# Will this change to a Trainium2 kernel pass its check?

The kernel runs 3 model parts in a row (electra, cnx2, lstm) on the 8 cores of one Trainium2 chip. It is written with Tile and Bass and kept as a source tree under src/, which a build step joins into one file. The check builds it, runs it in the instruction-level simulator with the race detector on, and compares the outputs with a reference. The source before the change passes.

## The change

~~~diff
--- a/src/common/map.py
+++ b/src/common/map.py
@@ -10,6 +10,7 @@
     kept = a.stack(weights, electra.KEPT + cnx2.MAIL + cnx2.KEPT)
     state = a.stack(kept, lstm.STATE)
     a.stack(kept + nbytes(*lstm.STATE[0][1:]), lstm.LAST)
+    a.stack(kept + sum(nbytes(*t[1:]) for t in lstm.STATE[0:3]) + 1024, electra.ROWS)
     bridge = a.stack(state, electra.CONSTS + electra.BRIDGE)
     work = max(a.stack(bridge, electra.FRONT), a.stack(bridge, electra.BACK), a.stack(state, cnx2.WORK))
     cweights = a.stack(work, cnx2.WEIGHTS)
--- a/src/electra/ffn.py
+++ b/src/electra/ffn.py
@@ -63,9 +63,9 @@
     spin(env, s, (3, 1), 2)
     marks = normalize(env, s, parts, "e_x1")
     s.dve.hold(nc.gpsimd, marks[-1])
-    m = pool(nc.gpsimd.tensor_tensor(out=a["e_y0"][:], in0=a["e_nx"][:], in1=vec[:, 4, :], op=Op.mult))
+    m = pool(nc.gpsimd.tensor_tensor(out=a["e_y0"][:], in0=a["e_nx"][:], in1=vec[:, 1, :], op=Op.mult))
     pool.hold(nc.gpsimd, m)
-    s.note("e_y0", (pool, pool(nc.gpsimd.tensor_tensor(out=a["e_y0"][:], in0=a["e_y0"][:], in1=vec[:, 5, :], op=Op.add))))
+    s.note("e_y0", (pool, pool(nc.gpsimd.tensor_tensor(out=a["e_y0"][:], in0=a["e_y0"][:], in1=vec[:, 2, :], op=Op.add))))
     s.done(pe, pe.n, "e_hid", "e_wdown")
     s.done(s.act, s.act.n, "e_hid", "e_mv")
     s.done(s.dve, s.dve.n, "e_t", "e_stats", "e_mv", "e_nx")
--- a/src/electra/layer.py
+++ b/src/electra/layer.py
@@ -1,5 +1,4 @@
 from src.cnx2 import prepare as cnx2
-from src.common.pe import spin
 from src.electra import attend, ffn, leave, loads, qkv, rows
 from src.lstm import prepare as lstm
 def run(env, s, small, behind_mix, by_pool):
@@ -11,12 +10,12 @@
     issue(s, loads.third(env) + behind_mix(), gate=s.board["e_mix_sent"][0])
     rows.between(env, s)
     groups(s, env.nc.gpsimd, *by_pool(0))
-    spin(env, s, (2, 0), 3)
     marks = rows.mix_out(env, s)
     hid = ffn.up(env, s, marks, lambda: cnx2.diagonals(env, s, 0, 3, 7))
     lstm.initial_rows(env, s)
     groups(s, env.nc.gpsimd, *by_pool(1))
     marks = ffn.down(env, s, hid)
+    groups(s, env.nc.gpsimd, *by_pool(2))
     leave.turn(env, s, marks)
     cnx2.cols(env, s, 1, (2, 0))
     lstm.initial(env, s, (2, 1))
--- a/src/electra/loads.py
+++ b/src/electra/loads.py
@@ -13,7 +13,7 @@
     return [env.ins[f"electra_{n}"] for n in ("g_a", "b_a", "g_m", "b_m")]
 def rows(env):
     a, ins = env.arena, env.ins
-    out = [Load("e_vec", a["e_vec"][:, i, :], ins[f"electra_{n}"].partition_broadcast(KEEP)) for i, n in enumerate(("b_o", "g_a", "b_a", "b_down", "g_m", "b_m"))]
+    out = [Load("e_rows", a["e_rows"][0:1, i, :], ins[f"electra_{n}"].unsqueeze(0)) for i, n in enumerate(("b_o", "g_a", "b_a", "b_down", "g_m", "b_m"))]
     return out + [Load("e_brow", a["e_brow"][0:1, :], ins["electra_b_up"].unsqueeze(0))]
 def second(env):
     a, ins = env.arena, env.ins
--- a/src/electra/plan.py
+++ b/src/electra/plan.py
@@ -7,7 +7,7 @@
 ]
 CONSTS = [
     ("e_bqk", (128, 1), BF16), ("e_bqk32", (128, 1), F32), ("e_bv", (64, 1), BF16), ("e_bv32", (64, 1), F32),
-    ("e_vec", (KEEP, 6, D), BF16),
+    ("e_vec", (KEEP, 3, D), BF16),
     ("e_res", (KEEP, D), BF16), ("e_stage", (16, 128), BF16), ("col_a", (128, 16), F32),
 ]
 BRIDGE = [
@@ -21,5 +21,6 @@
     ("e_t", (KEEP, D), F32), ("e_stats", (KEEP, 24), F32), ("e_nx", (KEEP, D), BF16),
     ("e_nT", (128, 4, KEEP), BF16), ("e_hid", (128, 16, KEEP), BF16),
 ]
+ROWS = [("e_rows", (1, 6, D), BF16)]
 KEPT = [("e_y0", (KEEP, D), BF16), ("e_y0all", (KEEP, HEADS, D), BF16)]
 
--- a/src/electra/rows.py
+++ b/src/electra/rows.py
@@ -8,12 +8,19 @@
 Act = mybir.ActivationFunctionType
 HALF = D // 2
 def between(env, s):
-    nc, a, vec, pool = env.nc, env.arena, env.arena["e_vec"], s.pool
+    nc, a, vec = env.nc, env.arena, env.arena["e_vec"]
     columns.turn(env, s, "e_stage", 16, (0, 1), "col_a")
     edge_masks(env, s)
-    env.stream.hold(nc.gpsimd, "e_vec")
-    pool(nc.gpsimd.tensor_tensor(out=a["e_bias"][:], in0=vec[:, 2, :], in1=vec[:, 3, :], op=Op.add))
-    s.done(pool, pool.n, "e_bias")
+    env.stream.hold(nc.tensor, "e_rows")
+    spread = (((1,), vec[:, 0, :]), ((2, 3), a["e_bias"][:]), ((4,), vec[:, 1, :]), ((5,), vec[:, 2, :]))
+    for (rows, out), bank in zip(spread, ((2, 0), (2, 1), (3, 0), (3, 1))):
+        ps = s.take(bank)[0:KEEP, :]
+        for i in rows:
+            mm = nc.tensor.matmul(ps, lhsT=a["ones"][0:1, 0:KEEP], rhs=a["e_rows"][0:1, i, :], start=i == rows[0], stop=i == rows[-1])
+        s.pe.hold(nc.scalar, s.pe(mm))
+        s.give(bank, s.act, s.act(nc.scalar.activation(out, ps, Act.Copy)))
+    s.note("e_vec", (s.act, s.act.n))
+    s.done(s.act, s.act.n, "e_vec", "e_bias")
     prepare.cols(env, s, 0, (0, 1))
     prepare.diagonals(env, s, 0, 0, 3)
 def normalize(env, s, parts, residual):
@@ -40,22 +47,23 @@
 def mix_out(env, s):
     nc, a, vec, x1, pe, pool = env.nc, env.arena, env.arena["e_vec"], env.arena["e_x1"], s.pe, s.pool
     parts = []
-    env.stream.hold(nc.tensor, "e_wo", "e_res", "e_vec")
+    env.stream.hold(nc.tensor, "e_wo", "e_res")
     bank = [s.take((0, half))[0:KEEP, 0:HALF] for half in range(2)]
     for half in range(2):
         cols = slice(HALF * half, HALF * half + HALF)
         nc.tensor.matmul(bank[half], lhsT=a["ident"][0:KEEP, 0:KEEP], rhs=a["e_res"][:, cols], start=True, stop=False)
-        nc.tensor.matmul(bank[half], lhsT=a["ident"][0:KEEP, 0:KEEP], rhs=vec[:, 0, cols], start=False, stop=False)
+        nc.tensor.matmul(bank[half], lhsT=a["ones"][0:1, 0:KEEP], rhs=a["e_rows"][0:1, 0, cols], start=False, stop=False)
     s.need(nc.tensor, "e_mixR")
     for half in range(2):
         for h in range(HEADS):
             mm = nc.tensor.matmul(bank[half], lhsT=a["e_mixR"][:, h, :], rhs=a["e_wo"][:, h, HALF * half:HALF * half + HALF], start=False, stop=h == HEADS - 1)
         parts.append((bank[half], pe(mm)))
     spin(env, s, (3, 1), 2)
-    s.done(pe, pe.n, "e_mixR", "e_wo", "e_res", "e_vec", "ident")
+    s.done(pe, pe.n, "e_mixR", "e_wo", "e_res", "e_rows", "ident")
     marks = normalize(env, s, parts, None)
     s.dve.hold(nc.gpsimd, marks[-1])
-    m = pool(nc.gpsimd.tensor_tensor(out=x1[:], in0=a["e_nx"][:], in1=vec[:, 1, :], op=Op.mult))
+    s.need(nc.gpsimd, "e_vec")
+    m = pool(nc.gpsimd.tensor_tensor(out=x1[:], in0=a["e_nx"][:], in1=vec[:, 0, :], op=Op.mult))
     pool.hold(nc.gpsimd, m)
     s.note("e_x1", (pool, pool(nc.gpsimd.tensor_tensor(out=x1[:], in0=x1[:], in1=a["e_bias"][:], op=Op.add))))
     return marks
--- a/src/schedule.py
+++ b/src/schedule.py
@@ -28,7 +28,7 @@
         w0, w1 = (cloads.weights(env, b) for b in range(2))
         electra.run(env, s, cloads.small(env, 0),
                     lambda: w0[0:1] + thin("sp", 0, 18) + lloads.initial(env),
-                    lambda i: ((lloads.state(env), cloads.small(env, 1)), (thin("pool", 18, 32),))[i])
+                    lambda i: ((lloads.state(env), cloads.small(env, 1)), (thin("pool", 18, 28),), (thin("pool", 28, 32),))[i])
         w_in, mlp = lloads.w_in(env), lloads.mlp(env)
         wo, up, md = mlp[0:8], mlp[8:16], mlp[16:19]
         pauses = [w0[1:] + wo[0:3], w1[0:1] + w_in[0:2] + up[0:2], w1[1:] + w_in[2:4], w_in[4:6] + wo[3:5], w_in[6:8] + wo[5:8] + up[2:4], [],
~~~

## Review

The diff places e_rows by a hand-made offset, kept plus the sizes of lstm.STATE[0:3] plus 1024, in src/common/map.py. This look reads that file whole: which other stacks cover those bytes?

~~~text
$ cat -n src/common/map.py | sed -n '1,60p'
1	from src.cnx2 import plan as cnx2
2	from src.common import constants
3	from src.common.arena import TOTAL, nbytes
4	from src.electra import plan as electra
5	from src.lstm import plan as lstm
6	def place(a):
7	    small = a.stack(0, constants.PLAN + cnx2.CONSTS + cnx2.SHARED + lstm.CONSTS)
8	    weights = a.stack(small, electra.WEIGHTS)
9	    assert a.stack(small, lstm.MLP + lstm.POST_ROWS) <= weights
10	    kept = a.stack(weights, electra.KEPT + cnx2.MAIL + cnx2.KEPT)
11	    state = a.stack(kept, lstm.STATE)
12	    a.stack(kept + nbytes(*lstm.STATE[0][1:]), lstm.LAST)
13	    bridge = a.stack(state, electra.CONSTS + electra.BRIDGE)
14	    work = max(a.stack(bridge, electra.FRONT), a.stack(bridge, electra.BACK), a.stack(state, cnx2.WORK))
15	    cweights = a.stack(work, cnx2.WEIGHTS)
16	    assert a.stack(work, lstm.POST) <= cweights
17	    end = a.stack(cweights, lstm.RECUR + lstm.STORED)
18	    assert end <= TOTAL
~~~

The printed file shows e_rows would lie inside the lstm.STATE region that starts at kept, which lstm.LAST also overlays from the first STATE tile's end. This look asks, following the names lstm.STATE and lstm.LAST: which tiles, shapes and sizes stand in those two lists, and what lies at 1024 bytes past the third tile?

~~~text
$ cat -n src/lstm/plan.py | sed -n '1,50p'
1	from src.common.arena import BF16, F32
2	from src.lstm.config import BATCH, H, MID, ROWS, SLOTS, STEPS, UNITS, V
3	RECUR = [("l_win", (128, SLOTS, 4, UNITS), BF16), ("l_wback", (128, SLOTS, 4, UNITS), BF16)]
4	MLP = [("l_wmup", (128, SLOTS, MID), BF16), ("l_wmdown", (128, 3, H), BF16), ("l_wo", (128, SLOTS, UNITS), BF16)]
5	CONSTS = [
6	    ("l_bin", (128, 4, UNITS), BF16), ("l_bo", (128, UNITS), BF16), ("l_bmd", (128, UNITS), BF16), ("l_stage", (27, 128), BF16),
7	    ("l_col", (128, 27), F32), ("l_colb", (128, 27), BF16), ("l_bmup", (128, 3), F32),
8	]
9	STATE = [
10	    ("l_h0", (BATCH, H), BF16), ("l_h0p", (BATCH, H), BF16), ("l_c0", (128, V), BF16), ("l_hT", (128, STEPS + 1, SLOTS * BATCH), BF16),
11	    ("l_if", (128, 2, 2 * V), F32), ("l_o", (128, 2, V), F32), ("l_gc", (128, 2 * V), F32), ("l_m", (128, 2 * V), F32), ("l_tc", (128, V), F32),
12	    ("l_h", (128, V), BF16), ("l_hs", (V, 2, 128), BF16),
13	]
14	POST_ROWS = [
15	    ("l_staged", (27, 128), BF16), ("l_y1r", (128, 3, 768), BF16), ("l_tr", (128, SLOTS, ROWS), BF16), ("l_X", (128, 2, SLOTS, ROWS), BF16), ("l_z", (128, 2, MID), BF16), ("l_sums", (128, MID), F32), ("l_zf", (128, MID), F32),
16	    ("l_hid", (128, 2, 3, ROWS), BF16), ("l_xT", (UNITS // 2, 2, 2, ROWS), BF16), ("l_xs", (128, 2, UNITS), BF16),
17	]
18	POST = [
19	    ("l_xres", (128, 2, UNITS), F32), ("l_xo", (128, 4, UNITS), F32),
20	    ("l_st", (128, 2, 6), F32), ("l_stall", (128, 2, 8, 6), F32), ("l_mv", (128, 2, 8), F32),
21	    ("l_psend", (128, 2, H), BF16), ("l_precv", (128, 4, 8, UNITS), BF16),
22	    ("l_own", (128, 2, UNITS), BF16), ("l_out2", (128, 8, UNITS), BF16),
23	]
24	LAST = [("l_out3", (BATCH, 8, UNITS), BF16)]
25	STORED = [(f"l_out{g}", (128, 8, UNITS), BF16) for g in range(2)]
~~~

STATE[0:3] is l_h0, l_h0p and l_c0, so e_rows begins 1024 bytes into l_hT, whose step slices are SLOTS times BATCH wide. This look asks for the constants BATCH, SLOTS, STEPS, H and V.

~~~text
$ grep -rnE '^(from|[A-Z_, ]+ ?=)|def nbytes|def stack|return .*(math|prod|size|// ?)|+\b(BATCH|SLOTS|STEPS|KEEP) =' src/lstm/config.py
1:STEPS, BATCH, H = 12, 32, 1536
2:UNITS, CT, V = 192, 4, 48
3:SLOTS = 12
4:XK = 6
5:MID = 384
6:TILES = (range(0, 4), range(4, 8), range(8, 11), range(11, 12))
7:ROWS = 128
8:EPS = 1e-5
10:    return 3 * (c % CT) + c // CT
~~~

SLOTS is 12 and BATCH is 32, so one l_hT step takes 12*32*2 = 768 bytes and e_rows starts inside step 1; D was not in those lines. This look asks, over the whole of src/: who touches l_hT, e_vec, e_bias and ones, and how is D defined?

~~~text
$ grep -rnE 'l_hT|e_vec|e_bias|"ones"|"l_c0"|def (nbytes|stack)|KEEP, |D, .*=|def (take|give|need|note|done|hold)\b|groups\(' src
src/electra/config.py:1:ROWS, D, HEADS, E, FF = 640, 512, 8, 64, 2048
src/electra/layer.py:13:    groups(s, env.nc.gpsimd, *by_pool(0))
src/electra/layer.py:18:    groups(s, env.nc.gpsimd, *by_pool(1))
src/electra/rows.py:11:    nc, a, vec, pool = env.nc, env.arena, env.arena["e_vec"], s.pool
src/electra/rows.py:14:    env.stream.hold(nc.gpsimd, "e_vec")
src/electra/rows.py:15:    pool(nc.gpsimd.tensor_tensor(out=a["e_bias"][:], in0=vec[:, 2, :], in1=vec[:, 3, :], op=Op.add))
src/electra/rows.py:16:    s.done(pool, pool.n, "e_bias")
src/electra/rows.py:41:    nc, a, vec, x1, pe, pool = env.nc, env.arena, env.arena["e_vec"], env.arena["e_x1"], s.pe, s.pool
src/electra/rows.py:43:    env.stream.hold(nc.tensor, "e_wo", "e_res", "e_vec")
src/electra/rows.py:44:    bank = [s.take((0, half))[0:KEEP, 0:HALF] for half in range(2)]
src/electra/rows.py:47:        nc.tensor.matmul(bank[half], lhsT=a["ident"][0:KEEP, 0:KEEP], rhs=a["e_res"][:, cols], start=True, stop=False)
src/electra/rows.py:48:        nc.tensor.matmul(bank[half], lhsT=a["ident"][0:KEEP, 0:KEEP], rhs=vec[:, 0, cols], start=False, stop=False)
src/electra/rows.py:55:    s.done(pe, pe.n, "e_mixR", "e_wo", "e_res", "e_vec", "ident")
src/electra/rows.py:60:    s.note("e_x1", (pool, pool(nc.gpsimd.tensor_tensor(out=x1[:], in0=x1[:], in1=a["e_bias"][:], op=Op.add))))
src/electra/plan.py:10:    ("e_vec", (KEEP, 6, D), BF16),
src/electra/plan.py:11:    ("e_res", (KEEP, D), BF16), ("e_stage", (16, 128), BF16), ("col_a", (128, 16), F32),
src/electra/plan.py:14:    ("e_mixT", (64, 648), BF16), ("e_mixR", (128, HEADS, KEEP), BF16), ("e_x1", (KEEP, D), F32), ("e_bias", (KEEP, D), F32), ("e_mv", (KEEP, 8), F32),
src/electra/plan.py:21:    ("e_t", (KEEP, D), F32), ("e_stats", (KEEP, 24), F32), ("e_nx", (KEEP, D), BF16),
src/electra/plan.py:24:KEPT = [("e_y0", (KEEP, D), BF16), ("e_y0all", (KEEP, HEADS, D), BF16)]
src/electra/leave.py:5:from src.electra.config import A_ROWS, B_ROWS, HALO, KEEP, WIN
src/electra/leave.py:44:    nc.sync.dma_start(out=y[0:256, :].rearrange("(r p) d -> p r d", p=A_ROWS), in_=al[WIN:KEEP, :, :])
src/electra/ffn.py:19:        m = pe(transpose(env, ps, a["e_nx"][:, 128 * k:128 * k + 128], ident[0:KEEP, 0:KEEP]))
src/electra/ffn.py:39:            nc.tensor.matmul(ps, lhsT=a["e_brow"][:, 128 * m:128 * m + 128], rhs=a["ones"][:, 0:KEEP], start=True, stop=False)
src/electra/ffn.py:53:    nc, a, vec, pe, pool = env.nc, env.arena, env.arena["e_vec"], s.pe, s.pool
src/electra/ffn.py:57:        ps = s.take((0, half))[0:KEEP, 0:HALF]
src/electra/ffn.py:72:    s.done(pool, pool.n, "e_vec", "e_bias", "e_x1", "e_nx", "e_y0")
src/electra/loads.py:3:from src.electra.config import A_ROWS, B_ROWS, HALO, KEEP, WIN
src/electra/loads.py:16:    out = [Load("e_vec", a["e_vec"][:, i, :], ins[f"electra_{n}"].partition_broadcast(KEEP)) for i, n in enumerate(("b_o", "g_a", "b_a", "b_down", "g_m", "b_m"))]
src/electra/loads.py:27:            Load("e_res", res[WIN:KEEP, :], x[bass.ds(pid * A_ROWS, A_ROWS), :])]
src/electra/attend.py:7:from src.electra.config import A_ROWS, B_ROWS, HALO, KEEP, ORDER, TILES, WIN
src/cnx2/conv.py:35:            mm = nc.tensor.matmul(total, lhsT=a["ones"][:], rhs=a["c_u"][:, k, :], start=k == 0, stop=k == KT - 1)
src/cnx2/conv.py:51:            mm = nc.tensor.matmul(squares, lhsT=a["ones"][:], rhs=a["c_sq"][:, k, :], start=k == 0, stop=k == KT - 1)
src/cnx2/ffn.py:10:    s.need(nc.tensor, f"c_wup{b}", "ones", "zeros")
src/schedule.py:17:    groups(s, nc.scalar, small[0:2], small[2:3], small[3:])
src/schedule.py:21:    groups(s, nc.gpsimd, eloads.residual(env), eloads.rows(env), columns.loads(env, "e_stage", eloads.vectors(env)))
src/common/arena.py:5:def nbytes(shape, dtype):
src/common/arena.py:17:    def stack(self, start, plan):
src/common/lines.py:9:    def hold(self, engine, mark):
src/common/lines.py:15:    def done(self, line, mark, *names):
src/common/lines.py:22:    def note(self, name, *marks):
(69 lines in all)
~~~

D is 512, so e_rows takes 6*512*2 = 6144 bytes; the 40-line cut hid the l_hT users, and of nbytes and stack the pattern printed the def lines alone. The diff also adds note, need and done marks; hold, done and note stand in src/common/lines.py. This look asks what each of them waits for and records.

~~~text
$ cat -n src/common/lines.py | sed -n '1,75p'
1	from contextlib import contextmanager
2	class Line:
3	    def __init__(self, tc, name, step=1, fresh=False):
4	        self.sem, self.step, self.n, self.name = tc.alloc_semaphore(name, fresh=fresh), step, 0, name
5	    def __call__(self, inst):
6	        inst.then_inc(self.sem, self.step)
7	        self.n += self.step
8	        return self.n
9	    def hold(self, engine, mark):
10	        engine.wait_ge(self.sem, mark)
11	class Section:
12	    def __init__(self, env, done):
13	        self.env, self.done_at, self.board, self.credit = env, done, {}, {}
14	        self.pe, self.act, self.dve, self.pool = env.lines
15	    def done(self, line, mark, *names):
16	        whole = [self.env.arena[n][:] if isinstance(n, str) else self.env.arena.pair_of(n) for n in names]
17	        self.done_at.setdefault((line.sem, mark), []).extend(whole)
18	    def close_lines(self):
19	        for line in (*self.env.lines, *self.env.transfers):
20	            if line.n:
21	                self.done_at.setdefault((line.sem, line.n), [])
22	    def note(self, name, *marks):
23	        self.board[name] = marks
24	    def need(self, engine, *names):
25	        for name in names:
26	            for line, mark in self.board[name]:
27	                line.hold(engine, mark)
28	    def meet(self, *engines):
29	        for engine in engines:
30	            for line in self.env.lines:
31	                line.hold(engine, line.n)
32	    def give(self, bank, line, mark):
33	        self.credit[bank] = (line, mark)
34	    def take(self, bank):
35	        if bank in self.credit:
36	            line, mark = self.credit.pop(bank)
37	            line.hold(self.env.nc.tensor, mark)
38	        return self.env.arena.banks[bank[0]][:, bank[1], :]
39	@contextmanager
40	def section(env, name):
41	    done = {}
42	    with env.tc.tile_critical(name=name, done=done):
43	        sec = Section(env, done)
44	        yield sec
45	        sec.close_lines()
~~~

The grep before named src/schedule.py:17 and :21 as the queue groups, with eloads.rows(env) on gpsimd in line 21. This look asks where e_rows is loaded, what stands ahead of it, and which calls come between that load and the recurrence.

~~~text
$ cat -n src/schedule.py | sed -n '1,60p'
1	from src.cnx2 import layer as cnx2
2	from src.cnx2 import loads as cloads
3	from src.common import columns, constants, exchange
4	from src.common.lines import section
5	from src.common.map import place
6	from src.electra import layer as electra
7	from src.electra import leave
8	from src.electra import loads as eloads
9	from src.lstm import layer as lstm
10	from src.lstm import loads as lloads
11	from src.lstm import rows as lrows
12	def start(env, s):
13	    nc, groups = env.nc, env.stream.issue_groups
14	    x, small = eloads.first(env)
15	    env.stream.issue(s, x)
16	    env.read_core_index("sp")
17	    groups(s, nc.scalar, small[0:2], small[2:3], small[3:])
18	    constants.build(env, s, 3072)
19	    exchange.hello(env, s)
20	    env.read_core_index("pool")
21	    groups(s, nc.gpsimd, eloads.residual(env), eloads.rows(env), columns.loads(env, "e_stage", eloads.vectors(env)))
22	def run(env):
23	    place(env.arena)
24	    constants.identity(env)
25	    with section(env, "main") as s:
26	        start(env, s)
27	        thin = lambda queue, a, b: lloads.w_back(env, queue)[a:b]
28	        w0, w1 = (cloads.weights(env, b) for b in range(2))
29	        electra.run(env, s, cloads.small(env, 0),
30	                    lambda: w0[0:1] + thin("sp", 0, 18) + lloads.initial(env),
31	                    lambda i: ((lloads.state(env), cloads.small(env, 1)), (thin("pool", 18, 32),))[i])
32	        w_in, mlp = lloads.w_in(env), lloads.mlp(env)
33	        wo, up, md = mlp[0:8], mlp[8:16], mlp[16:19]
34	        pauses = [w0[1:] + wo[0:3], w1[0:1] + w_in[0:2] + up[0:2], w1[1:] + w_in[2:4], w_in[4:6] + wo[3:5], w_in[6:8] + wo[5:8] + up[2:4], [],
35	                  up[4:6] + lloads.mlp_small(env), up[6:8], md[0:1], md[1:2], md[2:3]]
36	        cnx2.run(env, s, pauses)
37	        posts = lstm.run(env, s, pauses)
38	        banks = [b[:] for b in env.arena.banks]
39	        for line in (s.pe, s.act, s.dve):
40	            s.done(line, line.n, *banks)
41	    leave.store(env)
42	    lrows.store(env)
43	    for p in posts:
44	        p.store()
~~~

The e_rows load stands in start on gpsimd (schedule.py:21), before the electra, cnx2 and lstm runs, and lines.py shows take waiting on a bank's credit. The bytes 1024 to 7168 past l_c0 fall in l_hT if nothing is padded: who writes or reads l_hT, e_brow and constants?

~~~text
$ grep -rnE '\bhT\b|_hT"|l_h0p?"|"e_brow"|"ones|nbytes\(|def (stack|issue|issue_groups|pair_of)|memset|def spin|"e_res"|s\.give\(\(?[a-z(0-9]+.*\b[23]\b' src
src/electra/rows.py:38:        s.give((0, h), dve, marks[2 * h + 1])
src/electra/rows.py:43:    env.stream.hold(nc.tensor, "e_wo", "e_res", "e_vec")
src/electra/rows.py:47:        nc.tensor.matmul(bank[half], lhsT=a["ident"][0:KEEP, 0:KEEP], rhs=a["e_res"][:, cols], start=True, stop=False)
src/electra/rows.py:55:    s.done(pe, pe.n, "e_mixR", "e_wo", "e_res", "e_vec", "ident")
src/electra/plan.py:6:    ("e_brow", (128, 2048), BF16),
src/electra/plan.py:11:    ("e_res", (KEEP, D), BF16), ("e_stage", (16, 128), BF16), ("col_a", (128, 16), F32),
src/electra/ffn.py:32:    env.stream.hold(nc.tensor, "e_brow")
src/electra/ffn.py:39:            nc.tensor.matmul(ps, lhsT=a["e_brow"][:, 128 * m:128 * m + 128], rhs=a["ones"][:, 0:KEEP], start=True, stop=False)
src/electra/ffn.py:48:    s.done(pe, pe.n, "e_wup", "e_brow", "e_nT")
src/electra/loads.py:17:    return out + [Load("e_brow", a["e_brow"][0:1, :], ins["electra_b_up"].unsqueeze(0))]
src/electra/loads.py:24:    x, res, pid = env.ins["electra_x"], env.arena["e_res"], env.pid["pool"]
src/electra/loads.py:25:    return [Load("e_res", res[0:WIN - HALO, :], x[bass.ds(pid * B_ROWS + 253, WIN - HALO), :]),
src/electra/loads.py:26:            Load("e_res", res[WIN - HALO:WIN, :], x[bass.ds((pid * B_ROWS + 304) % 640, HALO), :]),
src/electra/loads.py:27:            Load("e_res", res[WIN:KEEP, :], x[bass.ds(pid * A_ROWS, A_ROWS), :])]
src/electra/attend.py:14:    nc.gpsimd.memset(mix[:, 0:HALO], 0.0)
src/electra/attend.py:15:    zeros = pool(nc.gpsimd.memset(mix[:, A_AT - HALO - 2:A_AT], 0.0))
src/electra/attend.py:33:            s.give((n % 2, i), act, expd[n])
src/electra/qkv.py:40:        s.give((2, i), act, act(nc.scalar.activation(a["e_kT"][0:64, cols], a.banks[2][64:128, i, 0:width], Act.Identity, bias=a["e_bqk32"][64:128, :])))
src/electra/qkv.py:58:    s.give((3, 0), dve, m)
src/cnx2/response.py:30:    s.give((3, 1), dve, m)
src/cnx2/conv.py:35:            mm = nc.tensor.matmul(total, lhsT=a["ones"][:], rhs=a["c_u"][:, k, :], start=k == 0, stop=k == KT - 1)
src/cnx2/conv.py:40:    s.give((2, 1), dve, m)
src/cnx2/conv.py:51:            mm = nc.tensor.matmul(squares, lhsT=a["ones"][:], rhs=a["c_sq"][:, k, :], start=k == 0, stop=k == KT - 1)
src/cnx2/conv.py:55:    s.give((2, 0), act, m)
src/cnx2/finish.py:33:            s.give((3, h), dve, marks[h])
src/cnx2/finish.py:42:        s.give((3, h), dve, m)
src/cnx2/ffn.py:10:    s.need(nc.tensor, f"c_wup{b}", "ones", "zeros")
src/cnx2/ffn.py:63:        s.give((k // 2, k % 2), *evac[k])
src/common/arena.py:5:def nbytes(shape, dtype):
src/common/arena.py:17:    def stack(self, start, plan):
src/common/arena.py:21:            start += nbytes(shape, dtype)
src/common/arena.py:26:    def pair_of(self, ap):
src/common/stream.py:10:    def issue(self, s, loads, gate=None):
src/common/stream.py:20:    def issue_groups(self, s, eng, *groups):
src/common/constants.py:4:    ("ident", (128, 128), BF16), ("ones", (128, 128), BF16), ("mean32", (128, 128), F32), ("part", (128, 32), BF16), ("zeros", (128, 512), BF16),
src/common/constants.py:11:    values = (("ones", 1.0), ("zeros", 0.0), ("part", 1 / 128), ("mean32", 1 / hid), ("eps5", 1e-5), ("eps6", 1e-6), ("tiny", 1e-30))
src/common/constants.py:13:        s.note(name, (s.dve, s.dve(nc.vector.memset(a[name][:], value))))
src/common/constants.py:14:    s.dve(nc.vector.memset(a["half"][:, 0:2], -0.5))
src/common/constants.py:15:    s.note("half", (s.dve, s.dve(nc.vector.memset(a["half"][:, 2:4], 0.5))))
src/common/constants.py:17:        m = s.dve(nc.vector.memset(a[name][64:128], 0.0))
(73 lines in all)
~~~

Constants.py:13 shows ones filled with 1.0 by DVE; the l_hT users and nbytes's rounding were again cut off or not printed. The diff's matmuls in rows.between take banks (2,0) to (3,1) and mix_out spins on (3,1). This look asks: which lines in src/ touch l_hT, take a bank, or spin?

~~~text
$ grep -rnE 'l_hT|\.take\(|spin\(|\.banks\[' src
src/electra/layer.py:14:    spin(env, s, (2, 0), 3)
src/electra/rows.py:32:    spin(env, s, (3, 1), 2)
src/electra/rows.py:44:    bank = [s.take((0, half))[0:KEEP, 0:HALF] for half in range(2)]
src/electra/rows.py:54:    spin(env, s, (3, 1), 2)
src/electra/leave.py:11:        ps = s.take(bank)[:, 0:WIN]
src/electra/leave.py:14:        spin(env, s, (3, 1), 0 if k < 3 else 3)
src/electra/ffn.py:17:        ps = s.take(bank)[:, 0:KEEP]
src/electra/ffn.py:20:        spin(env, s, (3, 1), 0 if k < 3 else 3)
src/electra/ffn.py:35:        bank = s.take(BANKS[g])
src/electra/ffn.py:57:        ps = s.take((0, half))[0:KEEP, 0:HALF]
src/electra/ffn.py:63:    spin(env, s, (3, 1), 2)
src/electra/attend.py:20:            ps = s.take((n % 2, i))
src/electra/attend.py:25:        peaked[n] = dve(nc.vector.tensor_reduce(out=a["e_max"][:, n:n + 1], in_=a.banks[n % 2][:, :, 0:320], axis=mybir.AxisListType.XY, op=Op.max, negate=True))
src/electra/attend.py:30:        expd[n] = act(nc.scalar.activation(a["e_p"][:, n % 2, :].rearrange("p (i c) -> p i c", i=2), a.banks[n % 2][:, :, 0:320], Act.Exp,
src/electra/attend.py:41:        ps = s.take(bank)
src/electra/attend.py:53:        mx = s.take(bank)[0:64, 0:128]
src/electra/attend.py:60:        mx = a.banks[3][0:64, n % 2, 0:128]
src/electra/qkv.py:14:        ps = s.take(bank)
src/electra/qkv.py:29:        qk, v = a.banks[2][:, t // 4, 128 * (t % 4):128 * (t % 4) + 128], a.banks[3][:, 0, 64 * t:64 * t + 64]
src/electra/qkv.py:38:        m = dve(nc.vector.tensor_scalar(out=a["e_qT"][0:64, cols], in0=a.banks[2][0:64, i, 0:width], scalar1=a["e_bqk32"][0:64, :], scalar2=0.125, op0=Op.add, op1=Op.mult))
src/electra/qkv.py:40:        s.give((2, i), act, act(nc.scalar.activation(a["e_kT"][0:64, cols], a.banks[2][64:128, i, 0:width], Act.Identity, bias=a["e_bqk32"][64:128, :])))
src/electra/qkv.py:57:    m = dve(nc.vector.tensor_copy(out=a["e_v"][:], in_=a.banks[3][:, 0, 0:320].rearrange("p (t e) -> p t e", t=TILES)))
src/cnx2/layer.py:20:        spin(env, s, (1, 0), 3)
src/cnx2/layer.py:22:        spin(env, s, (1, 0), 2)
src/cnx2/layer.py:26:        spin(env, s, (3, 0), 2)
src/cnx2/layer.py:28:        spin(env, s, (3, 0), 2)
src/cnx2/layer.py:36:        spin(env, s, (3, 1), 3)
src/cnx2/response.py:21:    bank, den, sc, hid = s.take((3, 1)), a["c_den"], a["c_scale"], a["c_hid"]
src/cnx2/response.py:27:    spin(env, s, (3, 0), 1)
src/cnx2/conv.py:13:        ps = s.take((0, h))[:, PAD:PAD + HALF]
src/cnx2/conv.py:24:    us = [a.banks[0][:, h, PAD:PAD + HALF].rearrange("p (k t) -> p k t", k=HK) for h in range(2)]
src/cnx2/conv.py:30:    spin(env, s, (1, 0), 1)
src/cnx2/conv.py:31:    total = s.take((2, 1))[:, PAD:PAD + OWN]
src/cnx2/conv.py:37:    spin(env, s, (1, 0), 1)
src/cnx2/conv.py:42:    squares = s.take((2, 0))[:, PAD:PAD + OWN]
src/cnx2/finish.py:23:        bank = s.take((3, h))
src/cnx2/ffn.py:12:        zero(env, s.take((k // 2, k % 2)))
src/cnx2/ffn.py:13:    ps = [s.take(bank)[:, PAD:PAD + POS] for bank in UP]
src/cnx2/ffn.py:41:    ps = [s.take((k // 2, k % 2)) for k in range(KT)]
src/common/lines.py:38:        return self.env.arena.banks[bank[0]][:, bank[1], :]
(77 lines in all)
~~~

The l_hT users in lstm were again beyond the cut; take and spin sites printed for electra and cnx2. The tile l_hT (lstm/plan.py:10) that e_rows overlays is the hidden state over STEPS, so the recurrence writes its later slices. This look asks who writes l_hT in src/lstm/recur.py, locally or from another core, and on what wait.

~~~text
$ cat -n src/lstm/recur.py | sed -n '1,80p'
1	from concourse import mybir
2	from concourse.alu_op_type import AluOpType as Op
3	from src.common.arena import BF16
4	from src.common.exchange import Mail
5	from src.lstm.config import BATCH, CT, SLOTS, V, XK, weight_slot
6	Act = mybir.ActivationFunctionType
7	G = 4 * V
8	class Recurrence:
9	    def __init__(self, env, s):
10	        self.env, self.s, self.mails = env, s, [Mail(env, f"l_h{i}", renew=True) for i in range(2)]
11	        self.arrived, self.updated = {}, {}
12	    def bank(self, i):
13	        return self.env.arena.banks[0][:, i % 2, 0:G]
14	    def gates(self, i, lhs, w, slots, start=False, stop=False):
15	        ps = self.bank(i)
16	        for c in slots:
17	            for j in range(CT):
18	                mm = self.env.nc.tensor.matmul(ps[BATCH * j:BATCH * j + BATCH, :].rearrange("p (g v) -> p g v", g=4), lhsT=lhs(c),
19	                                               rhs=w(c)[:, :, V * j:V * j + V], start=start and c == 0, stop=stop and c == slots[-1])
20	        return mm
21	    def bias(self, i):
22	        a = self.env.arena
23	        self.s.take((0, i % 2))
24	        return self.gates(i, lambda c: a["part"][:], lambda c: a["l_bin"][:], [0], start=True)
25	    def gates_x(self, i, slots, stop=False):
26	        a = self.env.arena
27	        return self.gates(i, lambda c: a["y1t"][:, c % XK, BATCH * i:BATCH * i + BATCH], lambda c: a["l_win"][:, c, :, :], slots, stop=stop)
28	    def gates_h(self, i, stop=True):
29	        a, nc = self.env.arena, self.env.nc
30	        if i in self.arrived:
31	            self.mails[(i - 1) % 2].arrived.hold(nc.tensor, self.arrived[i])
32	        mm = self.gates(i, lambda c: a["l_hT"][:, i, BATCH * c:BATCH * c + BATCH], lambda c: a["l_wback"][:, weight_slot(c), :, :], range(SLOTS), stop=stop)
33	        self.ready = self.s.pe(mm) if stop else None
34	    def cell(self, i):
35	        s, nc, a = self.s, self.env.nc, self.env.arena
36	        ps, gc, m2 = self.bank(i), a["l_gc"], a["l_m"]
37	        iff, o = a["l_if"][:, i % 2, :], a["l_o"][:, i % 2, :]
38	        s.pe.hold(nc.scalar, self.ready)
39	        s.act(nc.scalar.activation(gc[:, 0:V], ps[:, 2 * V:3 * V], Act.Tanh))
40	        m = s.act(nc.scalar.activation(iff, ps[:, 0:2 * V], Act.Sigmoid))
41	        s.act.hold(nc.vector, m)
42	        p = s.dve(nc.vector.tensor_tensor(out=m2[:], in0=iff, in1=gc[:], op=Op.mult))
43	        s.give((0, i % 2), s.act, s.act(nc.scalar.activation(o, ps[:, 3 * V:4 * V], Act.Sigmoid)))
44	        s.dve.hold(nc.vector, p)
45	        u = s.dve(nc.vector.tensor_tensor(out=gc[:, V:2 * V], in0=m2[:, 0:V], in1=m2[:, V:2 * V], op=Op.add))
46	        s.dve.hold(nc.scalar, u)
47	        t = s.act(nc.scalar.activation(a["l_tc"][:], gc[:, V:2 * V], Act.Tanh))
48	        s.act.hold(nc.vector, t)
49	        self.updated[i] = s.dve(nc.vector.tensor_tensor(out=a["l_h"][:], in0=o, in1=a["l_tc"][:], op=Op.mult))
50	    def share(self, i):
51	        env, s, nc, a = self.env, self.s, self.env.nc, self.env.arena
52	        pt, hs, mail = s.take((1, i % 2)).bitcast(BF16)[0:V, 0:128], a["l_hs"][:, i % 2, :], self.mails[i % 2]
53	        s.dve.hold(nc.tensor, self.updated[i])
54	        m = s.pe(nc.tensor.transpose(pt, a["l_h"][:], a["ident"][:]))
55	        s.pe.hold(nc.vector, m)
56	        mail.sent.hold(nc.vector, mail.sent.n)
57	        m = s.dve(nc.vector.tensor_copy(out=hs, in_=pt))
58	        s.give((1, i % 2), s.dve, m)
59	        s.dve.hold(nc.gpsimd, m)
60	        self.copied = m
61	        dst = a["l_hT"][:, i + 1, :].rearrange("p (k f) -> p k f", k=3)
62	        self.arrived[i + 1] = mail.send(env, dst, hs, "repeat", "R (k q) f -> S (q R) k f", k=3, q=16)
63	    def close(self):
64	        s = self.s
65	        s.done(s.pe, s.pe.n, "l_hT", "l_wback", "l_win", "y1t", "l_bin", "part", "l_h")
66	        s.done(s.act, s.act.n, "l_if", "l_o", "l_gc", "l_tc")
67	        s.done(s.dve, s.dve.n, "l_if", "l_o", "l_gc", "l_m", "l_tc", "l_h", "l_hs")
68	        for mail in self.mails:
69	            mail.close(s, ["l_hT"], ["l_hs"])
~~~

The recurrence writes l_hT step i+1 by share's mail to the cores (recur.py:61-62), after cell i, and reads it at line 32. The earlier grep showed attend.py:53 taking a bank and :60 using bank 3 before rows.between takes (2,0) to (3,1): are those banks given back with a credit on their last reader?

~~~text
$ cat -n src/electra/attend.py | sed -n '10,85p'
10	def run(env, s):
11	    nc, a, ident, mix = env.nc, env.arena, env.arena["ident"], env.arena["e_mixT"]
12	    pe, act, dve, pool = s.pe, s.act, s.dve, s.pool
13	    mail = Mail(env, "e_mix")
14	    nc.gpsimd.memset(mix[:, 0:HALO], 0.0)
15	    zeros = pool(nc.gpsimd.memset(mix[:, A_AT - HALO - 2:A_AT], 0.0))
16	    scored, peaked, expd, normed, turned, copied, mixed, kept = ({} for _ in range(8))
17	    def scores(n):
18	        t = ORDER[n]
19	        for i in range(2):
20	            ps = s.take((n % 2, i))
21	            mm = nc.tensor.matmul(ps[:, 0:320], lhsT=a["e_qT"][:, 128 * t:128 * t + 128], rhs=a["e_kT"][:, 320 * i:320 * i + 320], start=True, stop=True)
22	        scored[n] = pe(mm)
23	    def peak(n):
24	        pe.hold(nc.vector, scored[n])
25	        peaked[n] = dve(nc.vector.tensor_reduce(out=a["e_max"][:, n:n + 1], in_=a.banks[n % 2][:, :, 0:320], axis=mybir.AxisListType.XY, op=Op.max, negate=True))
26	    def soften(n):
27	        dve.hold(nc.scalar, peaked[n])
28	        if n >= 2:
29	            pe.hold(nc.scalar, turned[n - 2])
30	        expd[n] = act(nc.scalar.activation(a["e_p"][:, n % 2, :].rearrange("p (i c) -> p i c", i=2), a.banks[n % 2][:, :, 0:320], Act.Exp,
31	                                           bias=a["e_max"][:, n:n + 1], accum_out=a["e_sum"][:, n:n + 1]))
32	        for i in range(2):
33	            s.give((n % 2, i), act, expd[n])
34	    def normalize(n):
35	        p, total = a["e_p"][:, n % 2, :], a["e_sum"][:, n:n + 1]
36	        act.hold(nc.vector, expd[n])
37	        dve.hold(nc.vector, dve(nc.vector.reciprocal(total, total)))
38	        normed[n] = dve(nc.vector.tensor_scalar_mul(p, p, total))
39	    def turn(n):
40	        p, pt, bank = a["e_p"][:, n % 2, :], a["e_pT"][:, n % 2, :, :], (2, n % 2)
41	        ps = s.take(bank)
42	        dve.hold(nc.tensor, normed[n])
43	        for k in range(TILES):
44	            mm = nc.tensor.transpose(ps.bitcast(BF16)[:, 128 * k:128 * k + 128], p[:, 128 * k:128 * k + 128], ident[:])
45	        turned[n] = pe(mm)
46	        pe.hold(nc.scalar, turned[n])
47	        if n >= 2:
48	            pe.hold(nc.scalar, mixed[n - 2])
49	        copied[n] = act(nc.scalar.activation(pt, ps.bitcast(BF16)[:, 0:640].rearrange("p (k c) -> p k c", k=TILES), Act.Copy))
50	        s.give(bank, act, copied[n])
51	    def combine(n):
52	        pt, bank = a["e_pT"][:, n % 2, :, :], (3, n % 2)
53	        mx = s.take(bank)[0:64, 0:128]
54	        act.hold(nc.tensor, copied[n])
55	        for k in range(TILES):
56	            mm = nc.tensor.matmul(mx, lhsT=a["e_v"][:, k, :], rhs=pt[:, k, :], start=k == 0, stop=k == TILES - 1)
57	        mixed[n] = pe(mm)
58	    def keep(n):
59	        t, bank = ORDER[n], (3, n % 2)
60	        mx = a.banks[3][0:64, n % 2, 0:128]
61	        pe.hold(nc.vector, mixed[n])
62	        at = HALO + 128 * (t - 2) if t >= 2 else A_AT + 128 * t
63	        kept[n] = dve(nc.vector.tensor_scalar(out=mix[:, at:at + 128], in0=mx, scalar1=a["e_bv32"][:], scalar2=None, op0=Op.add))
64	        s.give(bank, dve, kept[n])
65	    s.need(nc.tensor, "e_qk", "e_v", "e_pad")
66	    scores(0)
67	    scores(1)
68	    peak(0)
69	    soften(0)
70	    peak(1)
71	    for n in range(TILES + 2):
72	        if n + 1 < TILES:
73	            soften(n + 1)
74	        if n + 2 < TILES:
75	            scores(n + 2)
76	        if n < TILES:
77	            normalize(n)
78	            turn(n)
79	        if n + 2 < TILES:
80	            peak(n + 2)
81	        if n >= 2:
82	            keep(n - 2)
83	        if 0 < n <= TILES:
84	            combine(n - 1)
85	        if n == 4:
~~~

Attend.py:50 and :64 give banks 2 and 3 back with ACT and DVE marks, and :42 holds PE on a DVE mark. Open: a peer's l_hT mail (recur.py:62) against mix_out's read of e_rows, spin's handling of (3,1), and WORK. Which mails does each stage send and await?

~~~text
$ grep -rnE 'Mail\(|\.send\(|arrived|def spin|credit|WORK|"c_diag|lstm\.run|run\(env, s|share\(|y1t"|e_vec"\]\[|l_hT' src
src/electra/layer.py:5:def run(env, s, small, behind_mix, by_pool):
src/electra/layer.py:9:    qkv.run(env, s)
src/electra/layer.py:10:    attend.run(env, s)
src/electra/leave.py:32:        self.env, self.mail, self.i = env, Mail(env, "e_y0"), 0
src/electra/leave.py:37:        self.mail.send(self.env, a["e_y0all"][:, :, cols], a["e_y0"][:, cols], "repeat", "R p f -> S p R f")
src/electra/loads.py:16:    out = [Load("e_vec", a["e_vec"][:, i, :], ins[f"electra_{n}"].partition_broadcast(KEEP)) for i, n in enumerate(("b_o", "g_a", "b_a", "b_down", "g_m", "b_m"))]
src/electra/attend.py:10:def run(env, s):
src/electra/attend.py:13:    mail = Mail(env, "e_mix")
src/electra/attend.py:88:            mail.send(env, a["e_mixR"][0:64, :, 0:WIN], windows(mix[:], 0, B_ROWS, 8, WIN), "rearrange", "R e S t -> S e R t")
src/electra/attend.py:90:    b = mail.send(env, a["e_mixR"][0:64, :, WIN:KEEP], windows(mix[:], A_AT, A_ROWS, 8, A_ROWS), "rearrange", "R e S t -> S e R t")
src/electra/attend.py:92:    s.note("e_mixR", (mail.arrived, b))
src/electra/qkv.py:7:def run(env, s):
src/cnx2/layer.py:4:def run(env, s, loads):
src/cnx2/layer.py:5:    h_mail, y_mail = ([Mail(env, f"c_{n}{h}", renew=h == 1) for h in range(2)] for n in "hy")
src/cnx2/layer.py:6:    z_mail = Mail(env, "c_z", renew=True)
src/cnx2/layer.py:12:        conv.share(env, s, h_mail)
src/cnx2/layer.py:24:        response.share(env, s, b, z_mail)
src/cnx2/layer.py:40:        m = h_mail[h].send(env, env.arena["y1all"][:, h, :, :], env.arena["c_y1"][:, h, :], "repeat", "R p f -> S p R f")
src/cnx2/layer.py:41:        s.note(f"y1all{h}", (h_mail[h].arrived, m))
src/cnx2/response.py:7:def share(env, s, b, mail):
src/cnx2/response.py:10:    s.note("c_sizes", (mail.arrived, mail.send(env, a["c_sizes"][:], a["c_ssq"][:, 0:MT], "repeat", "R p f -> S p R f")))
src/cnx2/plan.py:8:WORK = [
src/cnx2/plan.py:17:KEPT = [("c_y1", (128, 2, HK * OWN), BF16), ("y1all", (128, 2, 8, HK * OWN), BF16), ("y1t", (128, KT, POS), BF16)]
src/cnx2/conv.py:11:    s.need(nc.tensor, "c_xb", f"c_diag{b}")
src/cnx2/conv.py:16:                mm = nc.tensor.matmul(ps[:, OWN * i:OWN * i + OWN], lhsT=a[f"c_diag{b}"][:, KT * j + HK * h + i, :],
src/cnx2/conv.py:19:    s.done(s.pe, s.pe.n, f"c_diag{b}", "c_xb")
src/cnx2/conv.py:66:def share(env, s, mails):
src/cnx2/conv.py:69:        m = mails[h].send(env, env.arena[f"c_hall{h}"][:], env.arena[f"c_h{h}"][:], "repeat", "R p f -> S p R f")
src/cnx2/conv.py:70:        s.note(f"c_hall{h}", (mails[h].arrived, m))
src/cnx2/ffn.py:68:            arrived = mail[h].send(env, a["c_recv"][:, h, :, :], a["c_send"][:, h, :, :].rearrange("p s f -> p (s f)"), "rearrange", "R p (S f) -> S p R f")
src/cnx2/ffn.py:69:            s.note(f"c_recv{h}", (mail[h].arrived, arrived))
src/cnx2/prepare.py:14:        m = s.dve(nc.vector.tensor_tensor(out=a[f"c_diag{b}"][:, KT * j:KT * j + KT, :], in0=repeat(a["ident"][:], KT),
src/cnx2/prepare.py:16:    s.note(f"c_diag{b}", (s.dve, m))
src/cnx2/prepare.py:17:    s.done(s.dve, m, f"c_diag{b}", f"c_colb{b}", "ident")
src/schedule.py:29:        electra.run(env, s, cloads.small(env, 0),
src/schedule.py:36:        cnx2.run(env, s, pauses)
src/schedule.py:37:        posts = lstm.run(env, s, pauses)
src/common/lines.py:13:        self.env, self.done_at, self.board, self.credit = env, done, {}, {}
src/common/lines.py:33:        self.credit[bank] = (line, mark)
src/common/lines.py:35:        if bank in self.credit:
(89 lines in all)
~~~

The lines showed c_h and c_ssq broadcasts and the y1all broadcast (cnx2/layer.py:40) before lstm.run (schedule.py:37), but neither spin's body nor WORK's tiles. This look asks: does spin take (3,1)'s credit before writing, and is c_diag, written in rows.between, in WORK, which now lies against shifted electra tiles?

~~~text
$ grep -rnE 'f?"c_[^)]*\([^)]*\), (BF16|F32)|^(WORK|WEIGHTS|SHARED|CONSTS|MAIL|BRIDGE) =|def spin|env\.nc\.tensor\.matmul|, bank, |for _ in range|s\.take\(bank\)( |$)' src
src/electra/plan.py:3:WEIGHTS = [
src/electra/plan.py:8:CONSTS = [
src/electra/plan.py:13:BRIDGE = [
src/electra/attend.py:16:    scored, peaked, expd, normed, turned, copied, mixed, kept = ({} for _ in range(8))
src/electra/attend.py:41:        ps = s.take(bank)
src/electra/qkv.py:14:        ps = s.take(bank)
src/cnx2/plan.py:3:WEIGHTS = [(f"c_{n}{b}", s, BF16) for b in range(2) for n, s in (
src/cnx2/plan.py:5:CONSTS = [(f"c_{n}{b}", s, d) for b in range(2) for n, s, d in (
src/cnx2/plan.py:7:SHARED = [("c_xb", (128, KT, WIN), BF16)]
src/cnx2/plan.py:8:WORK = [
src/cnx2/plan.py:9:    ("c_x", (128, KT, WIN), F32), ("c_u", (128, KT, OWN), BF16), ("c_sq", (128, KT, OWN), BF16), ("c_c", (128, KT, OWN), F32),
src/cnx2/plan.py:10:    ("c_mean", (128, OWN), F32), ("c_std", (128, OWN), F32), ("c_rstd", (128, OWN), F32),
src/cnx2/plan.py:11:    ("c_h0", (128, HK * OWN), BF16), ("c_h1", (128, HK * OWN), BF16), ("c_hid", (128, MT, POS), BF16), ("c_junk", (128, MT, POS), BF16),
src/cnx2/plan.py:12:    ("c_ssq", (128, 4), F32), ("c_size", (128, 3), F32), ("c_sizes", (128, 8, 3), F32), ("c_gs", (128, 4), F32), ("c_den", (128, 4), F32),
src/cnx2/plan.py:13:    ("c_scale", (128, 4), F32), ("c_junk2", (128, 24), F32),
src/cnx2/plan.py:14:    ("c_send", (128, 2, 8, HK * WIN), BF16), ("c_recv", (128, 2, 8, HK * WIN), BF16),
src/cnx2/plan.py:16:MAIL = [("c_hall0", (128, 8, HK * OWN), BF16), ("c_hall1", (128, 8, HK * OWN), BF16)]
src/cnx2/plan.py:17:KEPT = [("c_y1", (128, 2, HK * OWN), BF16), ("y1all", (128, 2, 8, HK * OWN), BF16), ("y1t", (128, KT, POS), BF16)]
src/cnx2/prepare.py:7:    columns.turn(env, s, f"c_stage{b}", COLS, bank, f"c_col{b}", f"c_colb{b}")
src/common/lines.py:32:    def give(self, bank, line, mark):
src/common/columns.py:10:def turn(env, s, stage, rows, bank, f32, bf16=None):
src/common/fold.py:3:    nc, ps = env.nc, s.take(bank)
src/common/pe.py:3:    return env.nc.tensor.matmul(bank, lhsT=a["ones"][:], rhs=a["zeros"][:], start=True, stop=True)
src/common/pe.py:4:def spin(env, s, bank, n):
src/common/pe.py:5:    a, ps = env.arena, s.take(bank)
src/common/pe.py:6:    for _ in range(n):
src/common/pe.py:8:            env.nc.tensor.matmul(ps[32 * j:32 * j + 32, :], lhsT=a["ones"][:, 0:32], rhs=a["zeros"][:], start=True, stop=True)
src/common/pe.py:10:    return env.nc.tensor.matmul(out, lhsT=src, rhs=ident, start=True, stop=True)
src/lstm/recur.py:18:                mm = self.env.nc.tensor.matmul(ps[BATCH * j:BATCH * j + BATCH, :].rearrange("p (g v) -> p g v", g=4), lhsT=lhs(c),
src/lstm/layer.py:74:    for _ in range(QUARTERS.get(i, 0)):
src/lstm/plan.py:5:CONSTS = [
src/lstm/prepare.py:57:    ps = (s.take(bank) if ks[0] == 0 else a.banks[bank[0]][:, bank[1], :])[:, 0:MID]
src/lstm/post.py:124:        ps = (s.take(bank) if ks[0] == 0 else a.banks[bank[0]][:, bank[1], :])[0:r, 0:MID]
~~~

The lines answered the question: spin takes the bank's credit (pe.py:5), and no c_diag stands in the printed WORK lines (cnx2/plan.py:9-14). Line 15 was not printed. Still open: the bodies of stream.py, arena.py, lstm/prepare.py and leave.turn. Does the changed kernel pass the check?

## Verdict

1. Six e_vec rows, formerly broadcast by DMA, become e_rows on partition 0. PE spreads rows 1 to 5 with ones (1.0, constants.py:11 and :13) and ACT copies the results; row 0 is added by a ones matmul in mix_out's own sums. The new indices match the loads order, and the bias sums rows 2 and 3.
2. Memory: e_rows starts 1024 bytes into l_hT (lstm/plan.py:10). A step is 12*32*2 = 768 bytes, l_hT 13*768 = 9984, and e_rows ends at 1024+6*512*2 = 7168. It misses step 0 and l_if, and reaches from within step 1 into step 9. LAST is 8*192*2 = 3072 bytes, the size of l_h0p, so it stays clear.
3. The weightiest risk is a peer's mail into step 1 (recur.py:61-62) during mix_out's e_rows read. It follows cell 0, whose gates read y1t (recur.py:27); y1all comes from all cores (cnx2/layer.py:40). That y1t waits for y1all is likely, not read.
4. Banks: attend.py:50 and :64 give credits, the new takes wait on them, and spin takes (3,1) (pe.py:5). attend.py:42 puts PE behind DVE's memset of ones.
5. The gpsimd reads of e_vec and e_bias wait on the last ACT mark.
6. BRIDGE and BACK shift by 3*512*2 = 3072 bytes under WORK. Its writers likely follow e_y0; this stays open, as do stream.hold and the split of thin. Both weigh little.

Forecast: passes.

## The check

~~~text
tile_stack_electra_cnx2_lstm.py: 41 modules, 1708 lines
Relative error of output 0 in the simulator: 4.166e-03
Relative error of output 1 in the simulator: 5.172e-03
Relative error of output 2 in the simulator: 6.088e-03
1 passed
~~~

## What the pass rests on

The check passed, with relative errors of 4.166e-03 to 6.088e-03; a pass does not close the stream.hold left open. The diff's first wait is that hold on e_rows in rows.between. This look asks how src/common/stream.py counts loads: does the e_rows hold wait on its own semaphore, or one that other holds of PE also reach?

~~~text
$ cat -n src/common/stream.py | sed -n '1,50p'
1	RING = 16
2	LOADED = 16
3	class Load:
4	    def __init__(self, name, dst, src):
5	        self.name, self.dst, self.src = name, dst, src
6	class Stream:
7	    def __init__(self, env):
8	        self.env, self.at, self.own, self.here = env, 0, 0, {}
9	        self.ring = [env.tc.alloc_semaphore(f"load{i}") for i in range(RING)]
10	    def issue(self, s, loads, gate=None):
11	        eng = self.env.nc.sync
12	        if gate and loads:
13	            gate[0].hold(eng, gate[1])
14	        for load in loads:
15	            slot, turn = self.at % RING, self.at // RING
16	            self.at += 1
17	            if turn:
18	                eng.wait_ge(self.ring[slot], LOADED * turn)
19	            self.start(s, eng, load, self.ring[slot], LOADED * (turn + 1))
20	    def issue_groups(self, s, eng, *groups):
21	        for group in groups:
22	            self.own += 1
23	            sem = self.env.tc.alloc_semaphore(f"own{self.own}")
24	            for load in group:
25	                self.start(s, eng, load, sem, LOADED * len(group))
26	    def start(self, s, eng, load, sem, count):
27	        eng.dma_start(out=load.dst, in_=load.src).then_inc(sem, LOADED)
28	        self.here.setdefault(load.name, []).append((sem, count))
29	        s.done_at.setdefault((sem, count), []).append(self.env.arena[load.name][:])
30	    def hold(self, engine, *names, first=None):
31	        for name in names:
32	            last = {sem.num: (sem, count) for sem, count in self.here[name][:first]}
33	            for sem, count in last.values():
34	                engine.wait_ge(sem, count)
~~~

Other new waits of the diff in src/electra/rows.py are PE's holds on bank credits in the new takes, the ACT hold on PE and the gpsimd need of e_vec. This look asks of the changed file: what do PE, ACT and DVE wait for in between, normalize and mix_out?

~~~text
$ cat -n src/electra/rows.py | sed -n '1,72p'
1	from concourse import mybir
2	from concourse.alu_op_type import AluOpType as Op
3	from src.cnx2 import prepare
4	from src.common import columns, norm
5	from src.common.constants import edge_masks
6	from src.common.pe import spin
7	from src.electra.config import D, EPS, HEADS, KEEP
8	Act = mybir.ActivationFunctionType
9	HALF = D // 2
10	def between(env, s):
11	    nc, a, vec = env.nc, env.arena, env.arena["e_vec"]
12	    columns.turn(env, s, "e_stage", 16, (0, 1), "col_a")
13	    edge_masks(env, s)
14	    env.stream.hold(nc.tensor, "e_rows")
15	    spread = (((1,), vec[:, 0, :]), ((2, 3), a["e_bias"][:]), ((4,), vec[:, 1, :]), ((5,), vec[:, 2, :]))
16	    for (rows, out), bank in zip(spread, ((2, 0), (2, 1), (3, 0), (3, 1))):
17	        ps = s.take(bank)[0:KEEP, :]
18	        for i in rows:
19	            mm = nc.tensor.matmul(ps, lhsT=a["ones"][0:1, 0:KEEP], rhs=a["e_rows"][0:1, i, :], start=i == rows[0], stop=i == rows[-1])
20	        s.pe.hold(nc.scalar, s.pe(mm))
21	        s.give(bank, s.act, s.act(nc.scalar.activation(out, ps, Act.Copy)))
22	    s.note("e_vec", (s.act, s.act.n))
23	    s.done(s.act, s.act.n, "e_vec", "e_bias")
24	    prepare.cols(env, s, 0, (0, 1))
25	    prepare.diagonals(env, s, 0, 0, 3)
26	def normalize(env, s, parts, residual):
27	    nc, a, t, nx, dve = env.nc, env.arena, env.arena["e_t"], env.arena["e_nx"], s.dve
28	    for h in range(2):
29	        cols, src = slice(HALF * h, HALF * h + HALF), parts[h][0]
30	        s.pe.hold(nc.vector, parts[h][1])
31	        if residual:
32	            s.need(nc.vector, residual)
33	            m = dve(nc.vector.tensor_tensor(out=t[:, cols], in0=src, in1=a["e_x1"][:, cols], op=Op.add))
34	            s.give((0, h), dve, m)
35	            dve.hold(nc.vector, m)
36	            src = t[:, cols]
37	        m = norm.row_chunk_stats(env, s, a["e_stats"], h, src)
38	    dve.hold(nc.tensor, m)
39	    spin(env, s, (3, 1), 2)
40	    m = norm.row_scale(env, s, a["e_stats"], 2, a["e_mv"][:], EPS)
41	    dve.hold(nc.vector, m)
42	    src = lambda k: t[:, 128 * k:128 * k + 128] if residual else parts[k // 2][0][:, 128 * (k % 2):128 * (k % 2) + 128]
43	    marks = [norm.row_normal(env, s, nx[:, 128 * k:128 * k + 128], src(k), a["e_mv"]) for k in range(4)]
44	    for h in range(0 if residual else 2):
45	        s.give((0, h), dve, marks[2 * h + 1])
46	    return marks
47	def mix_out(env, s):
48	    nc, a, vec, x1, pe, pool = env.nc, env.arena, env.arena["e_vec"], env.arena["e_x1"], s.pe, s.pool
49	    parts = []
50	    env.stream.hold(nc.tensor, "e_wo", "e_res")
51	    bank = [s.take((0, half))[0:KEEP, 0:HALF] for half in range(2)]
52	    for half in range(2):
53	        cols = slice(HALF * half, HALF * half + HALF)
54	        nc.tensor.matmul(bank[half], lhsT=a["ident"][0:KEEP, 0:KEEP], rhs=a["e_res"][:, cols], start=True, stop=False)
55	        nc.tensor.matmul(bank[half], lhsT=a["ones"][0:1, 0:KEEP], rhs=a["e_rows"][0:1, 0, cols], start=False, stop=False)
56	    s.need(nc.tensor, "e_mixR")
57	    for half in range(2):
58	        for h in range(HEADS):
59	            mm = nc.tensor.matmul(bank[half], lhsT=a["e_mixR"][:, h, :], rhs=a["e_wo"][:, h, HALF * half:HALF * half + HALF], start=False, stop=h == HEADS - 1)
60	        parts.append((bank[half], pe(mm)))
61	    spin(env, s, (3, 1), 2)
62	    s.done(pe, pe.n, "e_mixR", "e_wo", "e_res", "e_rows", "ident")
63	    marks = normalize(env, s, parts, None)
64	    s.dve.hold(nc.gpsimd, marks[-1])
65	    s.need(nc.gpsimd, "e_vec")
66	    m = pool(nc.gpsimd.tensor_tensor(out=x1[:], in0=a["e_nx"][:], in1=vec[:, 0, :], op=Op.mult))
67	    pool.hold(nc.gpsimd, m)
68	    s.note("e_x1", (pool, pool(nc.gpsimd.tensor_tensor(out=x1[:], in0=x1[:], in1=a["e_bias"][:], op=Op.add))))
69	    return marks
~~~

The hunk in rows.py puts columns.turn on e_stage and edge_masks ahead of the e_rows hold on PE, and e_stage is loaded behind e_rows in schedule.py:21. This look asks: which hold does columns.turn place on PE, and on which engine does it evacuate its bank?

~~~text
$ cat -n src/common/columns.py | sed -n '1,40p'
1	from src.common.arena import BF16
2	from src.common.stream import Load
3	def loads(env, stage, vectors):
4	    row, out = 0, []
5	    for v in vectors:
6	        n = v.shape[0] // 128
7	        out.append(Load(stage, env.arena[stage][row:row + n, :], v.rearrange("(n c) -> n c", c=128)))
8	        row += n
9	    return out
10	def turn(env, s, stage, rows, bank, f32, bf16=None):
11	    nc, a = env.nc, env.arena
12	    ps = s.take(bank).bitcast(BF16)[:, 0:rows]
13	    if stage in env.stream.here:
14	        env.stream.hold(nc.tensor, stage)
15	    m = s.pe(nc.tensor.transpose(ps, a[stage][0:rows, :], a["ident"][0:rows, 0:rows]))
16	    s.pe.hold(nc.vector, m)
17	    for name in (f32, bf16) if bf16 else (f32,):
18	        m = s.dve(nc.vector.tensor_copy(out=a[name][:, 0:rows], in_=ps))
19	        s.note(name, (s.dve, m))
20	    s.give(bank, s.dve, m)
21	    s.done(s.pe, s.pe.n, stage, "ident", a.banks[bank[0]][:])
22	    s.done(s.dve, m, f32, *([bf16] if bf16 else []), a.banks[bank[0]][:])
23	    s.dve.hold(nc.vector, m)
~~~

Stream.py:20-34 shows one own semaphore per group, so the e_rows hold waits for its group's load count; rows.py:14 holds PE on it. The offset in map.py instead keeps e_rows clear of l_h0, l_h0p and l_c0. This look asks: which loads and steps in src/lstm write or read those three and l_hT?

~~~text
$ grep -rnE 'l_h0|l_c0|l_hT|def (state|initial|initial_rows|w_back)' src/lstm
src/lstm/recur.py:32:        mm = self.gates(i, lambda c: a["l_hT"][:, i, BATCH * c:BATCH * c + BATCH], lambda c: a["l_wback"][:, weight_slot(c), :, :], range(SLOTS), stop=stop)
src/lstm/recur.py:61:        dst = a["l_hT"][:, i + 1, :].rearrange("p (k f) -> p k f", k=3)
src/lstm/recur.py:65:        s.done(s.pe, s.pe.n, "l_hT", "l_wback", "l_win", "y1t", "l_bin", "part", "l_h")
src/lstm/recur.py:69:            mail.close(s, ["l_hT"], ["l_hs"])
src/lstm/plan.py:10:    ("l_h0", (BATCH, H), BF16), ("l_h0p", (BATCH, H), BF16), ("l_c0", (128, V), BF16), ("l_hT", (128, STEPS + 1, SLOTS * BATCH), BF16),
src/lstm/prepare.py:7:def initial_rows(env, s):
src/lstm/prepare.py:9:    env.stream.hold(nc.gpsimd, "l_h0")
src/lstm/prepare.py:10:    h0 = a["l_h0p"][:].rearrange("b (s c) -> b s c", s=SLOTS)
src/lstm/prepare.py:11:    m = s.pool(nc.gpsimd.tensor_copy(out=h0.rearrange("b s (q r) -> b s q r", r=8), in_=a["l_h0"][:].rearrange("b (r s q) -> b s q r", r=8, q=16)))
src/lstm/prepare.py:12:    s.note("l_h0p", (s.pool, m))
src/lstm/prepare.py:13:    s.done(s.pool, m, "l_h0", "l_h0p")
src/lstm/prepare.py:14:def initial(env, s, bank):
src/lstm/prepare.py:16:    h0, ps = a["l_h0p"][:].rearrange("b (s c) -> b s c", s=SLOTS), s.take(bank).bitcast(BF16)
src/lstm/prepare.py:17:    s.need(nc.tensor, "l_h0p")
src/lstm/prepare.py:22:    m2 = s.dve(nc.vector.tensor_copy(out=a["l_hT"][:, 0, :], in_=ps[:, 0:SLOTS * BATCH]))
src/lstm/prepare.py:24:    env.stream.hold(nc.vector, "l_c0")
src/lstm/prepare.py:25:    last = s.dve(nc.vector.tensor_copy(out=a["l_gc"][:, V:2 * V], in_=a["l_c0"][:]))
src/lstm/prepare.py:27:    s.done(s.pe, m, "l_h0p")
src/lstm/prepare.py:28:    s.done(s.dve, last, "l_c0")
src/lstm/post.py:41:        m = s.dve(self.nc.vector.tensor_copy(out=a["l_tr"][:, :, k:k + BATCH], in_=a["l_hT"][:, step + 1, :].rearrange("p (c b) -> p c b", b=BATCH)))
src/lstm/post.py:43:        s.done(s.dve, m, "l_tr", "l_hT")
src/lstm/post.py:48:            h = lambda c: a["l_hT"][:, self.steps[0] + 1, BATCH * c:BATCH * c + BATCH]
src/lstm/post.py:68:        s.done(s.pe, m, "l_hT", "l_tr", "l_wo")
src/lstm/loads.py:4:def state(env):
src/lstm/loads.py:6:    return [Load("l_h0", a["l_h0"][:], ins["lstm_h0"]),
src/lstm/loads.py:7:            *[Load("l_c0", a["l_c0"][BATCH * j:BATCH * j + BATCH, :], ins["lstm_c0"][:, bass.ds(u0 + V * j, V)]) for j in range(CT)]]
src/lstm/loads.py:8:def initial(env):
src/lstm/loads.py:14:def w_back(env, queue="sp"):
~~~

The lines showed lloads.state loading l_h0 (lstm/loads.py:6), initial_rows writing l_h0p (prepare.py:11), initial writing step 0 of l_hT (prepare.py:22) and share the later steps (recur.py:61). The l_h0 load is issued at layer.py:12 of the changed file, ahead of mix_out. What does the check report when e_rows starts at kept, over l_h0 and l_h0p?

The offset past l_h0, l_h0p and l_c0 keeps e_rows off bytes that the state load fills while e_rows is still needed. With e_rows at kept, its 6144 bytes on partition 0 cover those of l_h0 and l_h0p there, 3072 bytes each. The l_h0 load is issued on gpsimd between rows.between and mix_out, and the printed lines show no hold that puts it after the e_rows load or after the PE reads of e_rows. The kernel should fail with RaceCondition on the l_h0 load against those accesses, or with a read of e_rows that finds bytes written through l_h0.

~~~diff
--- a/src/common/map.py
+++ b/src/common/map.py
@@ -10,7 +10,7 @@
     kept = a.stack(weights, electra.KEPT + cnx2.MAIL + cnx2.KEPT)
     state = a.stack(kept, lstm.STATE)
     a.stack(kept + nbytes(*lstm.STATE[0][1:]), lstm.LAST)
-    a.stack(kept + sum(nbytes(*t[1:]) for t in lstm.STATE[0:3]) + 1024, electra.ROWS)
+    a.stack(kept, electra.ROWS)
     bridge = a.stack(state, electra.CONSTS + electra.BRIDGE)
     work = max(a.stack(bridge, electra.FRONT), a.stack(bridge, electra.BACK), a.stack(state, cnx2.WORK))
     cweights = a.stack(work, cnx2.WEIGHTS)
~~~

The check likely fails with a data race: RaceCondition between the gpsimd load of l_h0 and an access to e_rows. Less likely, PE's read of e_rows in mix_out is reported as potentially conflicting with l_h0.

~~~text
tile_stack_electra_cnx2_lstm.py: 41 modules, 1708 lines
E   concourse.bass_interp.WorkerRaceCondition: Worker process crashed during simulation: 1 (exit code 1), 2 (exit code 1), 3 (exit code 1), 4 (exit code 1), 5 (exit code 1), 6 (exit code 1), 7 (exit code 1), 8 (exit code 1)
E   Worker 1 raised bass_rust.RaceCondition: Single-core race (core 0)
E   WRITE(timed_kernel/l_h0_153) without proper synchronization with prior op READ(timed_kernel/e_rows_165) which is PE instruction #122, but this WRITE is only synchronized with PE instructions through #120. The current op is SDMA packets on SWDGE queue 0 (qPoolDynamic) engines 0,1,2,3,4,5,6,7,8,9,10,11,12,13,14,15 (#14 on engine 0).
E   Prior Instruction I-619 :  PE Matmult wait:S[act]>=14 out=[dt.float32@pair2_set:[[1024, 86], [1, 512]]] in=[dt.bfloat16@timed_kernel/e_rows_165_set+512:[[3072, 1], [1, 512]], dt.bfloat16@timed_kernel/ones_97_set:[[128, 1], [1, 86]]] start_tensor_calc=True stop_tensor_calc=True tile_size=(32, 128) tile_position=(0, 0)  update:S[pe]++1 layer=timed_kernel
E   Current Instruction I-652 :  PL DMACopy out=[dt.bfloat16@timed_kernel/l_h0_153_set:[[1536, 32], [1, 1536]]] in=[dt.bfloat16@lstm_h0_set:[[1536, 32], [1, 1536]]] queue=qPoolDynamic mode=Copy oob_is_err=True cce_op=AluOpType.bypass single_packet=False ant_dge_precooked=False  update:S[own7]+=16 layer=timed_kernel
E   Prior READ AP: PhysicalAccessPattern(ap=[[3072, 1], [1, 512]], offset=512, dtype=dt.bfloat16, dynamic_ap_info=None, memref='timed_kernel/e_rows_165', memsetref='timed_kernel/e_rows_165_set', shape_register=None, bass_ap=None)
E   Current WRITE AP: PhysicalAccessPattern(ap=[[1536, 32], [1, 1536]], offset=0, dtype=dt.bfloat16, dynamic_ap_info=None, memref='timed_kernel/l_h0_153', memsetref='timed_kernel/l_h0_153_set', shape_register=None, bass_ap=None)
E   Shadow view of prior READ:255
E   Shadow view of current WRITE:263
E   Prior Instruction Traceback:
E     File "test_sim_stack_electra_cnx2_lstm.py", line 1161, in test_tile_stack_electra_cnx2_lstm
E       _rtest()
E     File "test_sim_stack_electra_cnx2_lstm.py", line 867, in test_tile_stack_electra_cnx2_lstm
E       _ret = tile_stack_electra_cnx2_lstm_kernel(tc, ins, outs)
E     File "src/main.py:13, in tile_stack_electra_cnx2_lstm_kernel
E       schedule__run(common_env__Env(tc, ins, outs))
E     File "src/schedule.py:29, in schedule__run
E       electra_layer__run(env, s, cnx2_loads__small(env, 0),
E     File "src/electra/layer.py:11, in electra_layer__run
E       electra_rows__between(env, s)
E     File "src/electra/rows.py:19, in electra_rows__between
E       mm = nc.tensor.matmul(ps, lhsT=a["ones"][0:1, 0:electra_config__KEEP], rhs=a["e_rows"][0:1, i, :], start=i == rows[0], stop=i == rows[-1])
E   Current Instruction Traceback:
E     File "test_sim_stack_electra_cnx2_lstm.py", line 1161, in test_tile_stack_electra_cnx2_lstm
E       _rtest()
E     File "test_sim_stack_electra_cnx2_lstm.py", line 867, in test_tile_stack_electra_cnx2_lstm
E       _ret = tile_stack_electra_cnx2_lstm_kernel(tc, ins, outs)
E     File "src/main.py:13, in tile_stack_electra_cnx2_lstm_kernel
E       schedule__run(common_env__Env(tc, ins, outs))
E     File "src/schedule.py:29, in schedule__run
E       electra_layer__run(env, s, cnx2_loads__small(env, 0),
E     File "src/electra/layer.py:12, in electra_layer__run
E       groups(s, env.nc.gpsimd, *by_pool(0))
E     File "src/common/stream.py:25, in issue_groups
E       self.start(s, eng, load, sem, common_stream__LOADED * len(group))
E     File "src/common/stream.py:27, in start
E       eng.dma_start(out=load.dst, in_=load.src).then_inc(sem, common_stream__LOADED)
E   caused by RuntimeError: in instruction I-652: OpDebugInfo(OpDebugInfoData { op_name: None, tensorizer_id: None, filename: Some("tile_stack_electra_cnx2_lstm.py"), lineno: Some(104), bass_funcname: Some("common_stream__Stream.start"), kernel_name: Some("test_tile_stack_electra_cnx2_lstm:timed_kernel"), 
E   (The other workers' errors are in this exception's `raised`, and on stderr.)
1 failed
~~~

## Why

In src/common/map.py, the offset past l_h0, l_h0p and l_c0, plus 1024 bytes, places e_rows inside l_hT, off the tile that the gpsimd load of l_h0 fills. The changed kernel passed with it. With e_rows at kept, the run failed with RaceCondition: the l_h0 load (layer.py:12, semaphore own7) wrote without synchronization with PE instruction #122, a matmul reading e_rows (rows.py:19), being synchronized only through #120. That run moved the whole offset, so it does not isolate the 1024 bytes; neither run isolates the e_rows hold at rows.py:14 or the order before the mail into later l_hT steps (recur.py:61-62). In these runs, the check failed where the l_h0 load wrote bytes of an e_rows read it was not ordered behind, and held where l_h0 shared no bytes with e_rows.

Read before the verdict: src/common/map.py:1-60, src/lstm/plan.py:1-50, src/common/lines.py:1-75, src/schedule.py:1-60, src/lstm/recur.py:1-80, src/electra/attend.py:10-85.
